# Will this change to a Trainium2 kernel pass its check?

The kernel runs 3 model parts in a row (nomic, lumina, bloom560) on the 8 cores of one Trainium2 chip. It is written with Tile and Bass and kept as a source tree under src/, which a build step joins into one file. The check builds it, runs it in the instruction-level simulator with the race detector on, and compares the outputs with a reference. The source before the change passes.

## The change

~~~diff
--- a/src/common/attention.py
+++ b/src/common/attention.py
@@ -1,6 +1,5 @@
 from typing import Any, Callable, NamedTuple
 from src.common.kinds import ACT, ALU, AX, BF, EXP_SET, F32, P
-LEAD = 1
 WARM = 4
 class Block(NamedTuple):
     q: Any
@@ -52,94 +51,97 @@
             self.free["score", slot] = self.maxima = self.pipe.mark("vector", best)
         return [lambda t=t, c=c: unit(t, c) for c in range(self.nk // self.chunk) for t in range(b.w // P)]
     def rows(self, i, b):
-        nc, pipe, n = self.nc, self.pipe, b.w // P
+        nc, pipe, n, ps = self.nc, self.pipe, b.w // P, self.mix[i % 2]
         low, made = self.low[:, i % 2, :n], self.maxima
         if not self.single:
             neg = self.neg[:, i % 2]
             pipe.wait("vector", made, self.free.get(("low", i % 2)))
             made = pipe.mark("vector", nc.vector.tensor_tensor(low, neg[:, 0, :n], neg[:, 1, :n], ALU.min))
-        pipe.wait("tensor", made)
-        slot, ps = self.next_st()
+        pipe.wait("tensor", made, self.free.get(("mix", i % 2)))
         for t in range(n):
             last = nc.tensor.matmul(ps[64:65, t * P : (t + 1) * P], low[:, t : t + 1], self.consts.ident, start=True, stop=True)
-        turned = self.free["low", i % 2] = pipe.mark("tensor", last)
+        self.turned = self.free["low", i % 2] = pipe.mark("tensor", last)
+    def copy_rows(self, i, b):
+        nc, pipe = self.nc, self.pipe
         engine = "vector" if self.single else "scalar"
         copy = nc.vector.tensor_copy if self.single else nc.scalar.copy
-        pipe.wait(engine, turned)
-        self.ready = self.free["st", slot] = pipe.mark(engine, copy(b.q[64:65, b.q0 : b.q0 + b.w], ps[64:65, : b.w]))
+        pipe.wait(engine, self.turned)
+        made = pipe.mark(engine, copy(b.q[64:65, b.q0 : b.q0 + b.w], self.mix[i % 2][64:65, : b.w]))
+        self.ready = self.free["mix", i % 2] = made
     def next_st(self):
         slot = self.n_st % 2
         self.n_st += 1
         self.pipe.wait("tensor", self.free.get(("st", slot)))
         return slot, self.st[slot]
-    def block(self, i, blocks, units):
-        nc, pipe, tiles, b = self.nc, self.pipe, self.nk // P, blocks[i]
-        mix, prob, slots = self.mix[i % 2], self.prob[i % 2], []
-        mine, later = units.get(i + 1, []), units.get(i + 2, [])
-        def scores(t):
-            slot, ps = self.next_st()
-            pipe.wait("tensor", self.ready)
-            one = nc.tensor.matmul(ps[:, : b.w], b.k[:, t * P : (t + 1) * P], b.q[:, b.q0 : b.q0 + b.w], start=True, stop=True)
-            slots.append((slot, pipe.mark("tensor", one)))
-        def take(these, n):
-            for _ in range(min(n, len(these))):
-                these.pop(0)()
-        def due(t):
-            n, steps = len(mine) + sum(taken), tiles - 2
-            return min(n, -(-(t + 1) * n // steps)) - sum(taken)
-        taken = []
-        scores(0)
-        scores(1)
-        for t in range(tiles):
-            slot, done = slots[t]
-            pipe.wait("scalar", done, self.free.get(("prob", i % 2)) if t == 0 else None)
-            made = pipe.mark("scalar", nc.scalar.activation(prob[:, t, : b.w], self.st[slot][:, : b.w], ACT.Exp, scale=self.scale))
-            self.free["st", slot] = made
-            if t == 1 and i:
-                self.inverse(i - 1, blocks[i - 1])
-            if t == 3 and i:
-                self.store(i - 1, blocks[i - 1])
-            if t == tiles - 1 and i + 1 < len(blocks):
-                self.rows(i + 1, blocks[i + 1])
-            if t + 2 < tiles:
-                scores(t + 2)
+    def scores_t(self, b, t):
+        slot, ps = self.next_st()
+        self.pipe.wait("tensor", self.ready)
+        one = self.nc.tensor.matmul(ps[:, : b.w], b.k[:, t * P : (t + 1) * P], b.q[:, b.q0 : b.q0 + b.w], start=True, stop=True)
+        self.waiting.append((slot, self.pipe.mark("tensor", one)))
+    def step(self, i, b, t, tiles):
+        nc, pipe, (slot, done) = self.nc, self.pipe, self.waiting.pop(0)
+        mix, prob = self.mix[i % 2], self.prob[i % 2]
+        pipe.wait("scalar", done, self.free.get(("prob", i % 2)) if t == 0 else None)
+        made = pipe.mark("scalar", nc.scalar.activation(prob[:, t, : b.w], self.st[slot][:, : b.w], ACT.Exp, scale=self.scale))
+        self.free["st", slot] = made
+        def add():
             pipe.wait("tensor", made, self.free.get(("mix", i % 2)) if t == 0 else None)
             last = nc.tensor.matmul(mix[:, : b.w], b.v(t), prob[:, t, : b.w], start=t == 0, stop=t == tiles - 1)
-            n = due(t)
-            take(mine, n)
-            taken.append(n)
-        self.free["prob", i % 2] = pipe.mark("tensor", last)
-        take(later, LEAD)
-    def inverse(self, i, b):
-        nc, pipe = self.nc, self.pipe
-        good, sums = halves(b.top)
+            if t == tiles - 1:
+                self.free["prob", i % 2] = pipe.mark("tensor", last)
+        return add
+    def end(self, i, b, part):
+        nc, pipe, (good, sums) = self.nc, self.pipe, halves(b.top)
         mix, inv = self.mix[i % 2], self.inv[i % 2]
-        pipe.wait("scalar", self.free["prob", i % 2], self.free.get(("inv", i % 2)))
-        pipe.wait("scalar", pipe.mark("scalar", nc.scalar.activation(inv[good, : b.w], mix[sums, : b.w], ACT.Ln)))
-        self.inverted = pipe.mark("scalar", nc.scalar.activation(inv[good, : b.w], inv[good, : b.w], ACT.Exp, scale=-1.0))
-    def store(self, i, b):
-        good, _ = halves(b.top)
-        self.pipe.wait("vector", self.inverted)
-        last = self.pipe.mark("vector", b.store(self.nc.vector, self.mix[i % 2][good, : b.w], self.inv[i % 2][good, : b.w]))
-        self.free["mix", i % 2] = self.free["inv", i % 2] = last
-        self.stored[id(b.home)] = (b.home, last)
+        if part == 0:
+            pipe.wait("scalar", self.free["prob", i % 2], self.free.get(("inv", i % 2)))
+            self.inverted = pipe.mark("scalar", nc.scalar.activation(inv[good, : b.w], mix[sums, : b.w], ACT.Ln))
+        elif part == 1:
+            pipe.wait("scalar", self.inverted)
+            self.inverted = pipe.mark("scalar", nc.scalar.activation(inv[good, : b.w], inv[good, : b.w], ACT.Exp, scale=-1.0))
+        else:
+            pipe.wait("vector", self.inverted)
+            last = pipe.mark("vector", b.store(nc.vector, mix[good, : b.w], inv[good, : b.w]))
+            self.free["mix", i % 2] = self.free["inv", i % 2] = last
+            self.stored[id(b.home)] = (b.home, last)
     def run(self, blocks, beside=()):
         self.nc.scalar.preload_act_table_set(EXP_SET)
         for _ in range(WARM):
             self.nc.tensor.matmul(self.mix[1][:], self.consts.ident, self.consts.low[:].rearrange("p m n -> p (m n)"), start=True, stop=True)
-        units = {i: self.score_units(i, b) for i, b in enumerate(blocks)}
-        first, beside = units.pop(0), list(beside)
+        tiles, turn_at, self.waiting = self.nk // P, self.nk // P // 2, []
+        first, beside = self.score_units(0, blocks[0]), list(beside)
         for n, unit in enumerate(first):
             unit()
             while len(beside) > (len(first) - 1 - n) // 2:
                 beside.pop(0)()
+        plan = []
+        for i in range(1, len(blocks)):
+            units = self.score_units(i, blocks[i])
+            last = tiles * (i - 1) + turn_at - 2
+            plan += [(last - (len(units) - 1 - n) * tiles // len(units), unit) for n, unit in enumerate(units)]
+        def take(g):
+            while plan and plan[0][0] <= g:
+                plan.pop(0)[1]()
         self.rows(0, blocks[0])
-        for _ in range(min(LEAD, len(units[1]))):
-            units[1].pop(0)()
-        for i in range(len(blocks)):
-            self.block(i, blocks, units)
-        self.inverse(i, blocks[i])
-        self.store(i, blocks[i])
+        self.copy_rows(0, blocks[0])
+        take(-1)
+        steps = [(i, b, t) for i, b in enumerate(blocks) for t in range(tiles)]
+        for _, b, t in steps[:2]:
+            self.scores_t(b, t)
+        for g, (i, b, t) in enumerate(steps):
+            add = self.step(i, b, t, tiles)
+            if i and t in (0, 2, 3):
+                self.end(i - 1, blocks[i - 1], (0, 2, 3).index(t))
+            if t == turn_at + 1 and i + 1 < len(blocks):
+                self.copy_rows(i + 1, blocks[i + 1])
+            if g + 2 < len(steps):
+                self.scores_t(*steps[g + 2][1:])
+            add()
+            take(g)
+            if t == turn_at and i + 1 < len(blocks):
+                self.rows(i + 1, blocks[i + 1])
+        for part in range(3):
+            self.end(i, b, part)
 def bufs(make, tag, nk, chunk, first, last):
     out = [make(f"{tag}_prob{i}", nk // P * 1024, first, last) for i in range(2)]
     out += [make(f"{tag}_inv{i}", 2048, first, last) for i in range(2)]
--- a/src/common/rope.py
+++ b/src/common/rope.py
@@ -29,12 +29,13 @@
                 self.nc.tensor.transpose(ps[:, r, :], self.wide[i][:, r0 + r, :], self.consts.ident)
             (copy or self.nc.vector.tensor_copy)(home[:, :, r0 : r0 + step], ps[:].rearrange("q r p -> q p r"))
         return self.tables[i]
-def turn(nc, arena, consts_turn, tag, raw, cos, sin, n):
+def turn(nc, arena, consts, tag, raw, cos, sin, n):
     ps = arena.bank("turn", [P, n])
-    nc.tensor.matmul(ps[:], consts_turn, raw, start=True, stop=True)
     a = arena.tile(tag + "_ta", [P, 512], BF, bufs=2)
     b = arena.tile(tag + "_tb", [P, 512], BF, bufs=2)
     nc.vector.tensor_tensor(a[:, :n], raw, cos, ALU.mult)
-    nc.vector.tensor_tensor(b[:, :n], ps[:], sin, ALU.mult)
-    return a[:, :n], b[:, :n]
+    nc.vector.tensor_tensor(b[:, :n], raw, sin, ALU.mult)
+    nc.tensor.matmul(ps[:], consts.ident, a[:, :n], start=True, stop=False)
+    nc.tensor.matmul(ps[:], consts.turn_half, b[:, :n], start=False, stop=True)
+    return ps
 
--- a/src/nomic/inputs.py
+++ b/src/nomic/inputs.py
@@ -7,12 +7,12 @@
     tiles = []
     for t in range(0, TILES, 2):
         pair = arena.tile(f"n_x{t}", [P, 2, DIM], BF)
-        stream.load(pair, [(pair[:], src[:, t : t + 2, :])], "scalar" if t % 4 else "sync")
+        stream.load(pair, [(pair[:], src[:, t : t + 2, :])])
         tiles += [pair[:, 0, :], pair[:, 1, :]]
     return tiles
 def load_heads(arena, stream, ins, keys):
     tiles = [arena.tile(f"n_w{k}", [P, CHUNKS, 192], BF) for k in keys]
-    return [stream.load(w, [(w[:], ins[f"nomic_w_{k}"].rearrange("(p c) n -> p c n", p=P))], "scalar") for k, w in zip(keys, tiles)]
+    return [stream.load(w, [(w[:], ins[f"nomic_w_{k}"].rearrange("(p c) n -> p c n", p=P))]) for k, w in zip(keys, tiles)]
 def turn_x(nc, arena, consts, tiles, xt, t):
     ps = arena.bank("xt", [P, CHUNKS, P], BF)
     for c in range(CHUNKS):
@@ -30,7 +30,7 @@
     nc.gpsimd.dma_start(out=rest[:], in_=x[bass.ds(pid * REST, REST), :])
     return main, rest
 def load_tables(arena, stream, ins):
-    return rope.load_tables(arena, stream, "n", ins["nomic_cos"], ins["nomic_sin"], TOKENS, "scalar")
+    return rope.load_tables(arena, stream, "n", ins["nomic_cos"], ins["nomic_sin"], TOKENS)
 def load_columns(nc, arena, ins):
     return vectors.Columns(nc, arena, "n_vec", [(k, ins["nomic_" + k]) for k in ("g_a", "b_a")])
 def load_rows(nc, arena, ins):
--- a/src/nomic/qkv.py
+++ b/src/nomic/qkv.py
@@ -30,11 +30,10 @@
         nc, (n0, w) = self.nc, SPANS[n]
         span = slice(n0, n0 + w)
         raw = self.raw[which, n][:, :w]
-        a, b = rope.turn(nc, self.arena, self.consts.turn_half, "n", raw, self.cos[:, span], self.sin[:, span], w)
+        ps = rope.turn(nc, self.arena, self.consts, "n", raw, self.cos[:, span], self.sin[:, span], w)
         homes = [x[0:64, span] for x in self.k] if which else [self.q[0][0:64, span], self.both[64:128, span]]
         for h, home in enumerate(homes):
-            rows = slice(64 * h, 64 * h + 64)
-            nc.vector.tensor_tensor(home, a[rows], b[rows], ALU.add)
+            nc.scalar.copy(home, ps[64 * h : 64 * h + 64])
     def shared_half(self):
         nc, high = self.nc, slice(64, 128)
         for at, lo, hi, n in ((128, 256, 768, 512), (0, 0, 128, 128)):
@@ -61,20 +60,18 @@
         def pick():
             for i in range(2):
                 nc.vector.tensor_scalar(self.pick[:, i, :], self.consts.ident, self.consts.mask[:, i : i + 1], None, ALU.mult)
-        side = {0: (lambda: select(0),), 3: (lambda: select(1),), 4: (pick,), 5: (lambda: select(2),)}
+        side = {0: (lambda: select(0),), 1: (lambda: select(1), lambda: base.widen(0)), 2: (lambda: base.widen(1), lambda: select(2)), 5: (pick,)}
         units = [(which, n) for which in (0, 1) for n in range(len(SPANS))]
         for u in range(len(units) + 2):
             for step in side.get(u, ()):
                 step()
             if u < len(units):
                 self.project(*units[u])
-            if u == 0:
-                base.widen(0)
+            if u == 1:
                 self.cos = base.turn(0, "tab")
-            if u == 1:
-                base.widen(1)
+                self.consts.finish()
+            if u == 2:
                 self.sin = base.turn(1, "tab")
-                self.consts.finish()
             if u == len(units):
                 self.shared_half()
             if u >= 2:
~~~

## Review

The change rewrites the attention loop and the rope turn. What do the first lines of src/common/attention.py show about tiles, banks, marks and waits?

~~~text
$ cat -n src/common/attention.py | sed -n '1,80p'
1	from typing import Any, Callable, NamedTuple
2	from src.common.kinds import ACT, ALU, AX, BF, EXP_SET, F32, P
3	LEAD = 1
4	WARM = 4
5	class Block(NamedTuple):
6	    q: Any
7	    k: Any
8	    v: Callable
9	    q0: int
10	    w: int
11	    top: bool
12	    store: Callable
13	    home: Any = None
14	def halves(top):
15	    low, high = slice(0, 64), slice(64, 128)
16	    return (low, high) if top else (high, low)
17	class Attention:
18	    def __init__(self, arena, pipe, consts, tag, nk, chunk, scale):
19	        self.nc, self.pipe, self.consts, self.nk, self.chunk, self.scale = arena.nc, pipe, consts, nk, chunk, scale
20	        self.score = [arena.bank(f"score{i}", [P, 1024]) for i in range(2)]
21	        self.st = [arena.bank(f"st{i}", [P, 512]) for i in range(2)]
22	        self.mix = [arena.bank(f"mix{i}", [P, 512]) for i in range(2)]
23	        self.prob = [arena.tile(f"{tag}_prob{i}", [P, nk // P, 512], BF) for i in range(2)]
24	        self.inv = [arena.tile(f"{tag}_inv{i}", [P, 512], F32) for i in range(2)]
25	        self.single = nk == chunk
26	        self.neg = None if self.single else arena.tile(tag + "_neg", [P, 2, nk // chunk, 4], F32)
27	        self.low = arena.tile(tag + "_low", [P, 2, 4], BF)
28	        self.free = {}
29	        self.n_score = self.n_st = 0
30	        self.stored = {}
31	    def tiles(self):
32	        all3 = ("tensor", "vector", "scalar")
33	        out = [(t, ("tensor", "vector")) for t in self.score] + [(t, ("tensor", "scalar")) for t in self.prob]
34	        out += [(t, all3) for t in self.st]
35	        out += [(t, all3) for t in self.mix] + [(t, ("vector", "scalar")) for t in self.inv]
36	        out += [] if self.single else [(self.neg, ("vector",))]
37	        return out + [(self.low, ("tensor", "vector")), (self.consts.low, ("tensor",))]
38	    def score_units(self, i, b):
39	        def unit(t, c):
40	            slot = self.n_score % 2
41	            self.n_score += 1
42	            ps = self.score[slot]
43	            self.pipe.wait("tensor", self.free.get(("score", slot)))
44	            for j in range(0, self.chunk, 512):
45	                n, k0 = min(512, self.chunk - j), c * self.chunk + j
46	                last = self.nc.tensor.matmul(
47	                    ps[:, j : j + n], b.q[:, b.q0 + t * P : b.q0 + (t + 1) * P], b.k[:, k0 : k0 + n], start=True, stop=True
48	                )
49	            self.pipe.wait("vector", self.pipe.mark("tensor", last), self.free.get(("low", i % 2)) if self.single else None)
50	            out = self.low[:, i % 2, t : t + 1] if self.single else self.neg[:, i % 2, c, t : t + 1]
51	            best = self.nc.vector.reduce_max(out, ps[:, : self.chunk], AX.X, negate=True)
52	            self.free["score", slot] = self.maxima = self.pipe.mark("vector", best)
53	        return [lambda t=t, c=c: unit(t, c) for c in range(self.nk // self.chunk) for t in range(b.w // P)]
54	    def rows(self, i, b):
55	        nc, pipe, n = self.nc, self.pipe, b.w // P
56	        low, made = self.low[:, i % 2, :n], self.maxima
57	        if not self.single:
58	            neg = self.neg[:, i % 2]
59	            pipe.wait("vector", made, self.free.get(("low", i % 2)))
60	            made = pipe.mark("vector", nc.vector.tensor_tensor(low, neg[:, 0, :n], neg[:, 1, :n], ALU.min))
61	        pipe.wait("tensor", made)
62	        slot, ps = self.next_st()
63	        for t in range(n):
64	            last = nc.tensor.matmul(ps[64:65, t * P : (t + 1) * P], low[:, t : t + 1], self.consts.ident, start=True, stop=True)
65	        turned = self.free["low", i % 2] = pipe.mark("tensor", last)
66	        engine = "vector" if self.single else "scalar"
67	        copy = nc.vector.tensor_copy if self.single else nc.scalar.copy
68	        pipe.wait(engine, turned)
69	        self.ready = self.free["st", slot] = pipe.mark(engine, copy(b.q[64:65, b.q0 : b.q0 + b.w], ps[64:65, : b.w]))
70	    def next_st(self):
71	        slot = self.n_st % 2
72	        self.n_st += 1
73	        self.pipe.wait("tensor", self.free.get(("st", slot)))
74	        return slot, self.st[slot]
75	    def block(self, i, blocks, units):
76	        nc, pipe, tiles, b = self.nc, self.pipe, self.nk // P, blocks[i]
77	        mix, prob, slots = self.mix[i % 2], self.prob[i % 2], []
78	        mine, later = units.get(i + 1, []), units.get(i + 2, [])
79	        def scores(t):
80	            slot, ps = self.next_st()
~~~

These lines showed two score, st and mix banks, the wait on ("low", i % 2) in rows, and rows taking an st slot before the change. What do the rest of the old block loop and bufs show about order and buffers?

~~~text
$ cat -n src/common/attention.py | sed -n '80,159p'
80	            slot, ps = self.next_st()
81	            pipe.wait("tensor", self.ready)
82	            one = nc.tensor.matmul(ps[:, : b.w], b.k[:, t * P : (t + 1) * P], b.q[:, b.q0 : b.q0 + b.w], start=True, stop=True)
83	            slots.append((slot, pipe.mark("tensor", one)))
84	        def take(these, n):
85	            for _ in range(min(n, len(these))):
86	                these.pop(0)()
87	        def due(t):
88	            n, steps = len(mine) + sum(taken), tiles - 2
89	            return min(n, -(-(t + 1) * n // steps)) - sum(taken)
90	        taken = []
91	        scores(0)
92	        scores(1)
93	        for t in range(tiles):
94	            slot, done = slots[t]
95	            pipe.wait("scalar", done, self.free.get(("prob", i % 2)) if t == 0 else None)
96	            made = pipe.mark("scalar", nc.scalar.activation(prob[:, t, : b.w], self.st[slot][:, : b.w], ACT.Exp, scale=self.scale))
97	            self.free["st", slot] = made
98	            if t == 1 and i:
99	                self.inverse(i - 1, blocks[i - 1])
100	            if t == 3 and i:
101	                self.store(i - 1, blocks[i - 1])
102	            if t == tiles - 1 and i + 1 < len(blocks):
103	                self.rows(i + 1, blocks[i + 1])
104	            if t + 2 < tiles:
105	                scores(t + 2)
106	            pipe.wait("tensor", made, self.free.get(("mix", i % 2)) if t == 0 else None)
107	            last = nc.tensor.matmul(mix[:, : b.w], b.v(t), prob[:, t, : b.w], start=t == 0, stop=t == tiles - 1)
108	            n = due(t)
109	            take(mine, n)
110	            taken.append(n)
111	        self.free["prob", i % 2] = pipe.mark("tensor", last)
112	        take(later, LEAD)
113	    def inverse(self, i, b):
114	        nc, pipe = self.nc, self.pipe
115	        good, sums = halves(b.top)
116	        mix, inv = self.mix[i % 2], self.inv[i % 2]
117	        pipe.wait("scalar", self.free["prob", i % 2], self.free.get(("inv", i % 2)))
118	        pipe.wait("scalar", pipe.mark("scalar", nc.scalar.activation(inv[good, : b.w], mix[sums, : b.w], ACT.Ln)))
119	        self.inverted = pipe.mark("scalar", nc.scalar.activation(inv[good, : b.w], inv[good, : b.w], ACT.Exp, scale=-1.0))
120	    def store(self, i, b):
121	        good, _ = halves(b.top)
122	        self.pipe.wait("vector", self.inverted)
123	        last = self.pipe.mark("vector", b.store(self.nc.vector, self.mix[i % 2][good, : b.w], self.inv[i % 2][good, : b.w]))
124	        self.free["mix", i % 2] = self.free["inv", i % 2] = last
125	        self.stored[id(b.home)] = (b.home, last)
126	    def run(self, blocks, beside=()):
127	        self.nc.scalar.preload_act_table_set(EXP_SET)
128	        for _ in range(WARM):
129	            self.nc.tensor.matmul(self.mix[1][:], self.consts.ident, self.consts.low[:].rearrange("p m n -> p (m n)"), start=True, stop=True)
130	        units = {i: self.score_units(i, b) for i, b in enumerate(blocks)}
131	        first, beside = units.pop(0), list(beside)
132	        for n, unit in enumerate(first):
133	            unit()
134	            while len(beside) > (len(first) - 1 - n) // 2:
135	                beside.pop(0)()
136	        self.rows(0, blocks[0])
137	        for _ in range(min(LEAD, len(units[1]))):
138	            units[1].pop(0)()
139	        for i in range(len(blocks)):
140	            self.block(i, blocks, units)
141	        self.inverse(i, blocks[i])
142	        self.store(i, blocks[i])
143	def bufs(make, tag, nk, chunk, first, last):
144	    out = [make(f"{tag}_prob{i}", nk // P * 1024, first, last) for i in range(2)]
145	    out += [make(f"{tag}_inv{i}", 2048, first, last) for i in range(2)]
146	    out += [] if nk == chunk else [make(tag + "_neg", 8 * (nk // chunk) * 4, first, last)]
147	    return out + [make(tag + "_low", 16, first, last)]
~~~

The first read printed the Block fields; where blocks are built was not shown. Which files in src build Block or Attention, use bufs, rope.turn, LEAD, turn_half or finish?

~~~text
$ grep -rnE 'Block\(|Attention\(|bufs\(|\.turn\(|LEAD|turn_half|finish\(|\.inverse\(|\.run\(|def turn|class Pipe' src
src/bloom560/inputs.py:52:        self.vecs = self.columns.turn(consts, "b_vec")
src/bloom560/plan.py:40:    *norm_bufs(Buf, "b_ln1", CHUNKS, TOKENS, "b.in", "b.in"),
src/bloom560/plan.py:41:    *norm_bufs(Buf, "b_ln2", CHUNKS, TOKENS, "b.mix", "b.mix"),
src/bloom560/cache.py:16:    def turn(self, nc, consts, half, bank):
src/schedule.py:65:        heads.run(tiles, raw, tables)
src/schedule.py:73:        n_cols, l_vecs = n_cols.turn(consts), l_vecs.turn(consts)
src/schedule.py:94:        glu.run(nc, arena, "n", "n_glu", x1t[:].unsqueeze(1), blocks, len(blocks), [(acc, slice(0, n_config.MAIN), 1)], n_config.DIM, hooks=hooks)
src/schedule.py:116:            q, k, v = heads.run(tc)
src/schedule.py:126:        cache.turn(nc, consts, 0, "kt")
src/schedule.py:128:        x2, both = l_mix.run(nc, arena, consts, total, gate_a, y, ahead.scale_m, ahead.mod)
src/schedule.py:137:            n_out.append(Gather(tc, "n_out_1", rest.finish(n_rows)))
src/schedule.py:146:        turn_keys = lambda: cache.turn(nc, consts, 1, "kt2")
src/common/norm.py:29:def row_bufs(make, tag, first, last):
src/common/norm.py:55:def norm_bufs(make, tag, chunks, n, first, last):
src/common/pipe.py:2:class Pipe:
src/common/consts.py:33:        self.ident, self.turn_half, self.turn_pair, self.head_mean = (low[:, i, :] for i in range(4))
src/common/consts.py:42:    def finish(self):
src/common/rope.py:23:    def turn(self, i, bank="vec", copy=None):
src/common/rope.py:32:def turn(nc, arena, consts_turn, tag, raw, cos, sin, n):
src/common/vectors.py:18:    def turn(self, consts, bank="vec"):
src/common/attention.py:3:LEAD = 1
src/common/attention.py:5:class Block(NamedTuple):
src/common/attention.py:99:                self.inverse(i - 1, blocks[i - 1])
src/common/attention.py:112:        take(later, LEAD)
src/common/attention.py:137:        for _ in range(min(LEAD, len(units[1]))):
src/common/attention.py:141:        self.inverse(i, blocks[i])
src/common/attention.py:143:def bufs(make, tag, nk, chunk, first, last):
src/common/glu.py:53:def bufs(make, tag, n, lag, first, last):
src/nomic/mix.py:17:def turned(nc, arena, consts, tag, hat, cols):
src/nomic/inputs.py:16:def turn_x(nc, arena, consts, tiles, xt, t):
src/nomic/plan.py:27:    *attention.bufs(Buf, "n", TOKENS, KEY_CHUNK, "n.att", "n.att"),
src/nomic/plan.py:35:    *glu.bufs(Buf, "n", MAIN, 1, "n.ffn", "n.ffn2"),
src/nomic/plan.py:36:    *row_bufs(Buf, "n_ln", "n.mix", "n.ln2"),
src/nomic/plan.py:45:    *row_bufs(Buf, "nr_ln", "n.mix", "l.ffn"),
src/nomic/rest.py:10:    def turned(self, cols, rows):
src/nomic/rest.py:41:    def finish(self, rows):
src/nomic/attend.py:26:    att = Attention(arena, pipe, consts, "n", TOKENS, KEY_CHUNK, SCALE)
src/nomic/attend.py:27:    own = [Block(q[0], k[0], lambda t: v[:, t, 0, :], q0, w, True, _own_store(send[0], q0, w), send[0]) for q0, w in QUERY_BLOCKS]
src/nomic/attend.py:28:    both = [Block(q[1], k[1], lambda t: v[:, t, 1, :], q0, w, False, _shared_store(send[1], q0, consts.mask), send[1]) for q0, w in SHARED_BLOCKS]
src/nomic/attend.py:31:        att.run(own + both, [lambda g=g: heads.values(att, g) for g in range(-(-TILES // 4))])
(52 lines in all)
~~~

The first read did not show the callers of the changed rope turn. What does src/nomic/qkv.py show about engines, bank use and the order of units?

~~~text
$ cat -n src/nomic/qkv.py | sed -n '1,80p'
1	from src.common import project, rope
2	from src.common.kinds import ALU, BF, P
3	from src.nomic import inputs
4	from src.nomic.config import CHUNKS, HALF, TILES, TOKENS
5	SPANS = ((0, 512), (512, 512), (1024, 256))
6	class Heads:
7	    def __init__(self, nc, arena, consts):
8	        self.nc, self.arena, self.consts = nc, arena, consts
9	        self.xt = arena.tile("n_xt", [P, CHUNKS, TOKENS], BF)
10	        self.sel = arena.tile("n_wsel", [P, 3, CHUNKS, 128], BF)
11	        self.k = [arena.tile(f"n_k{i}", [P, TOKENS], BF) for i in range(2)]
12	        self.q = [arena.tile("n_q0", [P, TOKENS], BF), arena.tile("n_q1", [P, HALF], BF)]
13	        self.both = arena.tile("n_qall", [P, TOKENS], BF)
14	        for tile in self.q + self.k:
15	            nc.gpsimd.memset(tile[64:128, :], 0.0)
16	        for tile in self.k:
17	            nc.gpsimd.memset(tile[64:65, :], 1.0)
18	        self.v = arena.tile("n_v", [P, TILES, 2, 128], BF)
19	        nc.gpsimd.memset(self.v[:, :, 0, 64:128], 1.0)
20	        nc.gpsimd.memset(self.v[:, :, 1, 0:64], 1.0)
21	        self.pick = arena.tile("n_pick", [P, 2, P], BF)
22	        self.raw = {}
23	    def project(self, which, n):
24	        nc, (n0, w) = self.nc, SPANS[n]
25	        ps = self.arena.bank("qk", [P, w])
26	        project.accumulate(nc, ps[:], ((self.sel[:, which, c, :], self.xt[:, c, n0 : n0 + w]) for c in range(CHUNKS)))
27	        self.raw[which, n] = self.arena.tile("n_raw", [P, 512], BF, bufs=4)
28	        nc.scalar.copy(self.raw[which, n][:, :w], ps[:])
29	    def rotate(self, which, n):
30	        nc, (n0, w) = self.nc, SPANS[n]
31	        span = slice(n0, n0 + w)
32	        raw = self.raw[which, n][:, :w]
33	        a, b = rope.turn(nc, self.arena, self.consts.turn_half, "n", raw, self.cos[:, span], self.sin[:, span], w)
34	        homes = [x[0:64, span] for x in self.k] if which else [self.q[0][0:64, span], self.both[64:128, span]]
35	        for h, home in enumerate(homes):
36	            rows = slice(64 * h, 64 * h + 64)
37	            nc.vector.tensor_tensor(home, a[rows], b[rows], ALU.add)
38	    def shared_half(self):
39	        nc, high = self.nc, slice(64, 128)
40	        for at, lo, hi, n in ((128, 256, 768, 512), (0, 0, 128, 128)):
41	            ps = self.arena.bank("qk", [64, n])
42	            for i, first in enumerate((lo, hi)):
43	                nc.tensor.matmul(ps[:], self.pick[high, i, high], self.both[high, first : first + n], start=i == 0, stop=i == 1)
44	            nc.scalar.copy(self.q[1][0:64, at : at + n], ps[:])
45	    def values(self, att, g):
46	        nc, pipe, t0, slot = self.nc, att.pipe, 4 * g, g % 2
47	        n, ps = min(4, TILES - t0), att.mix[slot][:].rearrange("p (t n) -> p t n", n=P)
48	        pipe.wait("tensor", att.free.get(("mix", slot)))
49	        for t in range(n):
50	            tok = slice((t0 + t) * P, (t0 + t + 1) * P)
51	            last = project.accumulate(nc, ps[:, t, :], ((self.xt[:, c, tok], self.sel[:, 2, c, :]) for c in range(CHUNKS)))
52	        pipe.wait("scalar", pipe.mark("tensor", last))
53	        nc.scalar.copy(self.v[:, t0 : t0 + n, 0, 0:64], ps[:, :n, 0:64])
54	        att.free["mix", slot] = pipe.mark("scalar", nc.scalar.copy(self.v[:, t0 : t0 + n, 1, 64:128], ps[:, :n, 64:128]))
55	    def run(self, tiles, raw, tables):
56	        nc = self.nc
57	        for t in range(TILES):
58	            inputs.turn_x(nc, self.arena, self.consts, tiles, self.xt, t)
59	        select = lambda i: inputs.select_heads(nc, self.consts, raw, self.sel, i)
60	        base = rope.Tables(nc, self.arena, self.consts, "n", tables)
61	        def pick():
62	            for i in range(2):
63	                nc.vector.tensor_scalar(self.pick[:, i, :], self.consts.ident, self.consts.mask[:, i : i + 1], None, ALU.mult)
64	        side = {0: (lambda: select(0),), 3: (lambda: select(1),), 4: (pick,), 5: (lambda: select(2),)}
65	        units = [(which, n) for which in (0, 1) for n in range(len(SPANS))]
66	        for u in range(len(units) + 2):
67	            for step in side.get(u, ()):
68	                step()
69	            if u < len(units):
70	                self.project(*units[u])
71	            if u == 0:
72	                base.widen(0)
73	                self.cos = base.turn(0, "tab")
74	            if u == 1:
75	                base.widen(1)
76	                self.sin = base.turn(1, "tab")
77	                self.consts.finish()
78	            if u == len(units):
79	                self.shared_half()
80	            if u >= 2:
~~~

The first read did not show rope. What does src/common/rope.py show about widen, the table turn and the streams?

~~~text
$ cat -n src/common/rope.py | sed -n '1,45p'
1	from src.common.kinds import ALU, BF, P
2	def load_tables(arena, stream, tag, cos, sin, tokens, queue="sync"):
3	    out = []
4	    for key, src in (("cos", cos), ("sin", sin)):
5	        nat = arena.tile(f"{tag}_{key}_nat", [P, tokens // P, 32], BF)
6	        out.append(stream.load(nat, [(nat[:], src.rearrange("(p r) e -> p r e", p=P))], queue))
7	    return out
8	class Tables:
9	    def __init__(self, nc, arena, consts, tag, nat, pairs=False):
10	        self.nc, self.arena, self.consts, self.tag, self.nat, self.pairs = nc, arena, consts, tag, nat, pairs
11	        self.near = nat[0].shape[1]
12	        self.wide = [arena.tile(f"{tag}_{key}_wide", [P, self.near, P], BF) for key in ("cos", "sin")]
13	        self.tables = [arena.tile(f"{tag}_{key}", [P, self.near * P], BF) for key in ("cos", "sin")]
14	    def widen(self, i, h=None):
15	        nc, nat, near = self.nc, self.nat[i], self.near
16	        cut = self.wide[i][:] if h is None else self.wide[i][:, :, 64 * h : 64 * h + 64]
17	        if self.pairs:
18	            dst = cut.rearrange("p t (e r) -> p t e r", r=2)
19	            nc.scalar.copy(dst, nat[:].unsqueeze(3).to_broadcast([P, near, 32, 2]))
20	        else:
21	            dst = cut.rearrange("p t (r e) -> p t r e", e=32)
22	            nc.scalar.copy(dst, nat[:].unsqueeze(2).to_broadcast([P, near, dst.shape[2], 32]))
23	    def turn(self, i, bank="vec", copy=None):
24	        home = self.tables[i][:].rearrange("q (p r) -> q p r", r=self.near)
25	        step = self.near if self.near <= 8 else self.near // 2
26	        for r0 in range(0, self.near, step):
27	            ps = self.arena.bank(bank, [P, step, P], BF)
28	            for r in range(step):
29	                self.nc.tensor.transpose(ps[:, r, :], self.wide[i][:, r0 + r, :], self.consts.ident)
30	            (copy or self.nc.vector.tensor_copy)(home[:, :, r0 : r0 + step], ps[:].rearrange("q r p -> q p r"))
31	        return self.tables[i]
32	def turn(nc, arena, consts_turn, tag, raw, cos, sin, n):
33	    ps = arena.bank("turn", [P, n])
34	    nc.tensor.matmul(ps[:], consts_turn, raw, start=True, stop=True)
35	    a = arena.tile(tag + "_ta", [P, 512], BF, bufs=2)
36	    b = arena.tile(tag + "_tb", [P, 512], BF, bufs=2)
37	    nc.vector.tensor_tensor(a[:, :n], raw, cos, ALU.mult)
38	    nc.vector.tensor_tensor(b[:, :n], ps[:], sin, ALU.mult)
39	    return a[:, :n], b[:, :n]
~~~

The reads showed the duplicated 32-column tables and the old turn; the wide pattern was cut at 40 of 52 lines, so the callers are still incomplete. Which lines use turn_half, rope.turn, Attention, Block or att.run?

~~~text
$ grep -rnE 'rope\.|turn_half|Attention\(|Block\(|att\.run|\.finish\(|\.mix\[|\.free\[|next_st|"turn"|"tab"|"qk"' src
src/schedule.py:137:            n_out.append(Gather(tc, "n_out_1", rest.finish(n_rows)))
src/banks.py:5:    "xt": Banks(0, 1, 4), "tab": Banks(6, 1, 2), "qk": Banks(2, 1, 2), "turn": Banks(4, 1, 2), "vec": Banks(6, 1, 1), "mod": Banks(7, 1, 1),
src/banks.py:6:    **{f"{key}{i}": Banks(at, 1, 1) for key, places in (("ms", (0, 1)), ("qk", (2, 3, 6, 7)), ("turn", (4, 5)))
src/common/consts.py:33:        self.ident, self.turn_half, self.turn_pair, self.head_mean = (low[:, i, :] for i in range(4))
src/common/rope.py:33:    ps = arena.bank("turn", [P, n])
src/common/attention.py:5:class Block(NamedTuple):
src/common/attention.py:52:            self.free["score", slot] = self.maxima = self.pipe.mark("vector", best)
src/common/attention.py:62:        slot, ps = self.next_st()
src/common/attention.py:65:        turned = self.free["low", i % 2] = pipe.mark("tensor", last)
src/common/attention.py:69:        self.ready = self.free["st", slot] = pipe.mark(engine, copy(b.q[64:65, b.q0 : b.q0 + b.w], ps[64:65, : b.w]))
src/common/attention.py:70:    def next_st(self):
src/common/attention.py:77:        mix, prob, slots = self.mix[i % 2], self.prob[i % 2], []
src/common/attention.py:80:            slot, ps = self.next_st()
src/common/attention.py:97:            self.free["st", slot] = made
src/common/attention.py:111:        self.free["prob", i % 2] = pipe.mark("tensor", last)
src/common/attention.py:116:        mix, inv = self.mix[i % 2], self.inv[i % 2]
src/common/attention.py:117:        pipe.wait("scalar", self.free["prob", i % 2], self.free.get(("inv", i % 2)))
src/common/attention.py:123:        last = self.pipe.mark("vector", b.store(self.nc.vector, self.mix[i % 2][good, : b.w], self.inv[i % 2][good, : b.w]))
src/common/attention.py:124:        self.free["mix", i % 2] = self.free["inv", i % 2] = last
src/common/attention.py:129:            self.nc.tensor.matmul(self.mix[1][:], self.consts.ident, self.consts.low[:].rearrange("p m n -> p (m n)"), start=True, stop=True)
src/nomic/inputs.py:33:    return rope.load_tables(arena, stream, "n", ins["nomic_cos"], ins["nomic_sin"], TOKENS, "scalar")
src/nomic/attend.py:26:    att = Attention(arena, pipe, consts, "n", TOKENS, KEY_CHUNK, SCALE)
src/nomic/attend.py:27:    own = [Block(q[0], k[0], lambda t: v[:, t, 0, :], q0, w, True, _own_store(send[0], q0, w), send[0]) for q0, w in QUERY_BLOCKS]
src/nomic/attend.py:28:    both = [Block(q[1], k[1], lambda t: v[:, t, 1, :], q0, w, False, _shared_store(send[1], q0, consts.mask), send[1]) for q0, w in SHARED_BLOCKS]
src/nomic/attend.py:31:        att.run(own + both, [lambda g=g: heads.values(att, g) for g in range(-(-TILES // 4))])
src/nomic/qkv.py:25:        ps = self.arena.bank("qk", [P, w])
src/nomic/qkv.py:33:        a, b = rope.turn(nc, self.arena, self.consts.turn_half, "n", raw, self.cos[:, span], self.sin[:, span], w)
src/nomic/qkv.py:41:            ps = self.arena.bank("qk", [64, n])
src/nomic/qkv.py:47:        n, ps = min(4, TILES - t0), att.mix[slot][:].rearrange("p (t n) -> p t n", n=P)
src/nomic/qkv.py:54:        att.free["mix", slot] = pipe.mark("scalar", nc.scalar.copy(self.v[:, t0 : t0 + n, 1, 64:128], ps[:, :n, 64:128]))
src/nomic/qkv.py:60:        base = rope.Tables(nc, self.arena, self.consts, "n", tables)
src/nomic/qkv.py:73:                self.cos = base.turn(0, "tab")
src/nomic/qkv.py:76:                self.sin = base.turn(1, "tab")
src/nomic/qkv.py:77:                self.consts.finish()
src/lumina/tables.py:4:GAINS = ("q", "k", "qk")
src/lumina/tables.py:6:    return rope.load_tables(arena, stream, "l", ins["lumina_cos"], ins["lumina_sin"], TOKENS)
src/lumina/tables.py:10:        self.base, self.out = rope.Tables(nc, arena, consts, "l", nat, pairs=True), {}
src/lumina/plan.py:32:    *[Buf(f"l_{k}_{g}", TOKENS * 2, "n.ffn2", "l.qkv") for k in ("cos", "sin") for g in ("q", "k", "qk")],
src/lumina/plan.py:36:    *[Buf(f"l_{k}{h}", TOKENS * 2, "l.qkv", "l.att") for k in "qk" for h in range(HEADS)],
src/lumina/attend.py:12:    att = Attention(arena, pipe, consts, "l", TOKENS, TOKENS, SCALE)
(47 lines in all)
~~~

The old run order was shown, and blocks are joined in src/nomic/attend.py. What are the query blocks and their stores there?

~~~text
$ cat -n src/nomic/attend.py | sed -n '1,60p'
1	from src.common import exchange
2	from src.common.attention import Attention, Block, halves
3	from src.common.kinds import ALU, BF, P
4	from src.nomic.config import BLOCK, KEY_CHUNK, MAIN, QUERY_BLOCKS, REST, SCALE, SHARED_BLOCKS, TILES, TOKENS
5	def _own_store(send, q0, w):
6	    n = REST if q0 < 256 else MAIN
7	    if q0 < 256:
8	        out = send[:, q0 // REST : (q0 + w) // REST, MAIN:BLOCK]
9	    else:
10	        out = send[:, (q0 - 256) // MAIN : (q0 - 256 + w) // MAIN, 0:MAIN]
11	    cut = lambda x: x.rearrange("p (s n) -> p s n", n=n)
12	    return lambda vector, mix, inv: vector.tensor_tensor(out, cut(mix), cut(inv), ALU.mult)
13	def _shared_store(send, q0, mask):
14	    n, cols = (REST, slice(MAIN, BLOCK)) if q0 == 0 else (MAIN, slice(0, MAIN))
15	    good, _ = halves(False)
16	    cut = lambda x: x.rearrange("p (s n) -> p s n", n=n)
17	    def store(vector, mix, inv):
18	        for half in range(2):
19	            out, keep = send[good, 4 * half : 4 * half + 4, cols], mask[good, half : half + 1]
20	            last = vector.scalar_tensor_tensor(out, cut(mix), keep, cut(inv), ALU.mult, ALU.mult)
21	        return last
22	    return store
23	def attend(nc, tc, arena, pipe, consts, heads):
24	    q, k, v = heads.q, heads.k, heads.v
25	    send = [arena.tile("n_send0", [64, 8, BLOCK], BF), arena.tile("n_send1", [P, 8, BLOCK], BF)]
26	    att = Attention(arena, pipe, consts, "n", TOKENS, KEY_CHUNK, SCALE)
27	    own = [Block(q[0], k[0], lambda t: v[:, t, 0, :], q0, w, True, _own_store(send[0], q0, w), send[0]) for q0, w in QUERY_BLOCKS]
28	    both = [Block(q[1], k[1], lambda t: v[:, t, 1, :], q0, w, False, _shared_store(send[1], q0, consts.mask), send[1]) for q0, w in SHARED_BLOCKS]
29	    pipe.begin()
30	    with tc.tile_critical(name="n_att", done=pipe.done):
31	        att.run(own + both, [lambda g=g: heads.values(att, g) for g in range(-(-TILES // 4))])
32	        pipe.close(att.tiles() + [(v, ("tensor", "scalar")), (consts.mask, ("vector",)), *[(x, ("tensor", "scalar")) for x in q],
33	                                  *[(x, ("tensor",)) for x in [*k, heads.xt, heads.sel]]], att.stored.values())
34	    recv = arena.tile("n_recv", [P, 8, BLOCK], BF)
35	    exchange.all_to_all(tc, [[(recv[0:64], send[0][:]), (recv[64:128], send[1][64:128])]], "R p S n -> S p R n")
36	    return recv
~~~

The attention read left constants open. Which values do the TOKENS, KEY_CHUNK, QUERY_BLOCKS and SHARED_BLOCKS names have in each config?

~~~text
$ grep -rnE '^(TOKENS|TILES|KEY_CHUNK|QUERY_BLOCKS|SHARED_BLOCKS|HALF|SCALE|MAIN|REST|CHUNKS|DIM|KEYS|HEADS?|CONTEXT)\b.*=|_BLOCKS =' src
src/bloom560/config.py:1:TOKENS, DIM, CHUNKS = 16, 1024, 8
src/bloom560/config.py:2:HEADS, PAST, PARTS = 2, 512, 4
src/bloom560/config.py:6:SCALE, EPS = 0.125, 1e-5
src/bloom560/cache.py:4:HALF = TOKENS // 2
src/common/glu.py:3:TILES = WIDE // P
src/nomic/config.py:1:TOKENS, DIM, HIDDEN = 1280, 768, 3072
src/nomic/config.py:2:CHUNKS, TILES, HID_TILES = DIM // 128, TOKENS // 128, HIDDEN // 128
src/nomic/config.py:4:MAIN, REST = 128, 32
src/nomic/config.py:6:SCALE, EPS = 0.125, 1e-5
src/nomic/config.py:7:QUERY_BLOCKS = ((256, 512), (768, 512), (0, 256))
src/nomic/config.py:8:HALF = 640
src/nomic/config.py:9:SHARED_BLOCKS = ((128, 512), (0, 128))
src/nomic/config.py:10:KEY_CHUNK = 640
src/lumina/config.py:1:TOKENS, HALF_DIM, DIM, HIDDEN = 1024, 768, 1536, 4096
src/lumina/config.py:2:CHUNKS, HALF_CHUNKS, TILES = DIM // 128, HALF_DIM // 128, TOKENS // 128
src/lumina/config.py:3:HEADS, COLS = 3, 192
src/lumina/config.py:5:SCALE, EPS = 0.125, 1e-6
src/lumina/config.py:6:QUERY_BLOCKS = (((0, 512), (512, 512)), ((0, 512), (512, 256), (768, 256)), ((0, 512), (512, 512)))
src/lumina/qkv.py:5:TILES = ((1, "k"), (0, "q"), (2, "qk"))
~~~

Pipe was placed in src/common/pipe.py by the first grep, not yet read. How do mark and wait set semaphores?

~~~text
$ cat -n src/common/pipe.py | sed -n '1,60p'
1	ENGINES = ("tensor", "vector", "scalar")
2	class Pipe:
3	    def __init__(self, tc, name):
4	        self.nc = tc.nc
5	        self.sems = {e: tc.alloc_semaphore(f"{name}_{e}") for e in ENGINES}
6	        self.begin()
7	    def begin(self):
8	        self.count = dict.fromkeys(ENGINES, 0)
9	        self.seen = {e: dict.fromkeys(ENGINES, 0) for e in ENGINES}
10	        self.done = {}
11	    def mark(self, engine, inst):
12	        inst.then_inc(self.sems[engine], 1)
13	        self.count[engine] += 1
14	        return engine, self.count[engine]
15	    def wait(self, engine, *marks):
16	        for mark in marks:
17	            if mark is not None and self.seen[engine][mark[0]] < mark[1]:
18	                getattr(self.nc, engine).wait_ge(self.sems[mark[0]], mark[1])
19	                self.seen[engine][mark[0]] = mark[1]
20	    def close(self, tiles, early=()):
21	        for engine in ENGINES:
22	            mine = [tile[:] for tile, engines in tiles if engine in engines]
23	            if self.count[engine]:
24	                self.done[(self.sems[engine], self.count[engine])] = mine
25	        for tile, (engine, count) in early:
26	            self.done.setdefault((self.sems[engine], count), []).append(tile[:])
~~~

The grep showed turn_half and finish in src/common/consts.py lines 33 and 42. What does finish write, and which engine reads or writes the constants?

~~~text
$ cat -n src/common/consts.py | sed -n '1,70p'
1	import numpy as np
2	import concourse.bass as bass
3	from src.common.arena import Buf
4	from src.common.kinds import BF, F32, P
5	def _tables():
6	    eye = np.eye(P, dtype=np.float32)
7	    half = np.zeros((P, P), np.float32)
8	    pair = np.zeros((P, P), np.float32)
9	    heads = np.zeros((P, P), np.float32)
10	    for h in (0, 64):
11	        for i in range(32):
12	            half[h + 32 + i, h + i], half[h + i, h + 32 + i] = -1, 1
13	            pair[h + 2 * i + 1, h + 2 * i], pair[h + 2 * i, h + 2 * i + 1] = -1, 1
14	        heads[h : h + 64, h : h + 64] = 1 / 64
15	    return np.stack([eye, half, pair, heads], axis=1)
16	BUFS = [
17	    Buf("c_f32", 4 * P * 4, "n.in", "b.ffn"),
18	    Buf("c_bf", 4 * P * 2, "n.in", "b.ffn"),
19	    Buf("c_mask", 8, "n.in", "b.ffn"),
20	    Buf("c_ones_f", P * 4, "n.in", "b.ffn"),
21	    Buf("c_ones_b", P * 2, "n.in", "b.ffn"),
22	]
23	class Consts:
24	    def __init__(self, nc, arena):
25	        table = nc.inline_tensor(_tables(), name="const_mats")
26	        self.nc = nc
27	        mats = self.mats = arena.tile("c_f32", [P, 4, P], F32)
28	        low = self.low = arena.tile("c_bf", [P, 4, P], BF)
29	        nc.scalar.dma_start(out=mats[:, 0, :], in_=table[:, 0, :])
30	        nc.gpsimd.dma_start(out=mats[:, 1:, :], in_=table[:, 1:, :])
31	        nc.vector.tensor_copy(low[:, 0, :], mats[:, 0, :])
32	        self.ident_f = mats[:, 0, :]
33	        self.ident, self.turn_half, self.turn_pair, self.head_mean = (low[:, i, :] for i in range(4))
34	        masks = nc.inline_tensor(np.array([[1 - r % 2, r % 2] for r in range(8)], np.float32), name="const_mask")
35	        self.mask = arena.tile("c_mask", [P, 2], F32)
36	        self.pid = nc.gpsimd.partition_id()
37	        nc.gpsimd.dma_start(out=self.mask[:], in_=masks[bass.ds(self.pid, 1), :].squeeze(0).partition_broadcast(P))
38	        self.ones_f = arena.tile("c_ones_f", [P, P], F32)
39	        self.ones_b = arena.tile("c_ones_b", [P, P], BF)
40	        nc.vector.memset(self.ones_f[:], 1.0)
41	        nc.vector.memset(self.ones_b[:], 1.0)
42	    def finish(self):
43	        self.nc.vector.tensor_copy(self.low[:, 1:, :], self.mats[:, 1:, :])
~~~

Shown: nomic has 10 key tiles and two-chunk maxima, separate q tiles for own and shared blocks, and pipe semaphores with one incrementing engine each. Open hazards: rows now in mix banks, early copy into q row 64, plan order, engine order in Heads.run. Lumina builds Attention with TOKENS as chunk at src/lumina/attend.py line 12. Which q and k tiles do its blocks share, and what stores read the mix bank?

~~~text
$ cat -n src/lumina/attend.py | sed -n '1,50p'
1	from src.common import exchange
2	from src.common.attention import Attention, Block, halves
3	from src.common.kinds import ALU, BF, P
4	from src.lumina.config import BLOCK, HEADS, QUERY_BLOCKS, SCALE, TOKENS
5	def _store(send, top, q0, w):
6	    good, _ = halves(top)
7	    out = send[good, q0 // BLOCK : (q0 + w) // BLOCK, :]
8	    cut = lambda x: x.rearrange("p (s n) -> p s n", n=BLOCK)
9	    return lambda vector, mix, inv: vector.tensor_tensor(out, cut(mix), cut(inv), ALU.mult)
10	def attend(nc, tc, arena, pipe, consts, q, k, v):
11	    send = [arena.tile(f"l_send{h}", [P if h == 1 else 64, 8, BLOCK], BF) for h in range(HEADS)]
12	    att = Attention(arena, pipe, consts, "l", TOKENS, TOKENS, SCALE)
13	    blocks = [
14	        Block(q[h], k[h], lambda t, h=h: v[:, t, h, :], q0, w, h != 1, _store(send[h], h != 1, q0, w), send[h])
15	        for h in (2, 0, 1) for q0, w in QUERY_BLOCKS[h]
16	    ]
17	    pipe.begin()
18	    with tc.tile_critical(name="l_att", done=pipe.done):
19	        att.run(blocks)
20	        pipe.close(att.tiles() + [(v, ("tensor",)), *[(t, ("tensor", "vector")) for t in q], *[(t, ("tensor",)) for t in k]],
21	                   att.stored.values())
22	    recv = [arena.tile(f"l_recv{i}", [P if i == 0 else 64, 8, BLOCK], BF) for i in range(2)]
23	    groups = [[(recv[1][:], send[2][:])], [(recv[0][0:64], send[0][:]), (recv[0][64:128], send[1][64:128])]]
24	    return recv, exchange.all_to_all(tc, groups, "R p S n -> S p R n")
~~~

Shown: lumina blocks use distinct q spans. What result does the check give for the changed kernel?

## Verdict

1. The row matmuls move from an st bank to mix[(i+1)%2], the bank of block i-1. The store at t=3 precedes rows at t=5 (nomic, 10 tiles) or t=4 (lumina, 8 tiles); rows waits for ("mix", i%2), set by that store or by values (qkv.py 54). The first add of block i+1 waits for the row copy.
2. The copy into q row 64 now precedes the remaining scores of block i. QUERY_BLOCKS and SHARED_BLOCKS give each block its own span or q tile, and turned follows the score matmuls of that span.
3. Units of block i+1 end at tiles*i+turn_at-2, before rows at tiles*i+turn_at. A later maxima mark only waits longer. The copy at step 6 or 5 precedes the next block's first scores at step 8 or 6.
4. Pipe gives each semaphore one incrementing engine, and each wait names a mark already traced. The last tensor, scalar and vector accesses are marked before close.
5. Heads.run: both tables and finish precede rotate at u=2, select(1) precedes u=3, pick precedes shared_half. The sin table repeats every 32 rows, so multiplying before turn_half is equal. Raw, ta, tb and turn slots are read before reuse.
6. Rounding of the rotated q and k likely stays within tolerance; this weighs most and was not closed by a line.

Forecast: passes.

## The check

~~~text
tile_stack_nomic_lumina_bloom560.py: 45 modules, 1878 lines
Relative error of output 0 in the simulator: 3.917e-03
Relative error of output 1 in the simulator: 4.542e-03
Relative error of output 2 in the simulator: 5.939e-03
1 passed
~~~

## What the pass rests on

The check passed, with relative errors 3.917e-03, 4.542e-03 and 5.939e-03. In rows, the tensor wait on ("mix", i % 2) is new, since rows left the st banks. Does the race detector object when that one wait is gone?

The wait on ("mix", i % 2) in rows guards the mix bank against its earlier readers. In nomic, values(att, 2) fills columns 0 to 255 of mix0 and two scalar copies read them, row 64 included. rows(0) then writes mix0[64:65]. Without the wait, the tensor wait left in rows names the vector minimum, which does not follow the scalar copies of values(att, 2). The write should race with those reads. In lumina, the store of block 4 reads mix0[64:128] and rows(6) is likely exposed too.

~~~diff
--- a/src/common/attention.py
+++ b/src/common/attention.py
@@ -57,7 +57,7 @@
             neg = self.neg[:, i % 2]
             pipe.wait("vector", made, self.free.get(("low", i % 2)))
             made = pipe.mark("vector", nc.vector.tensor_tensor(low, neg[:, 0, :n], neg[:, 1, :n], ALU.min))
-        pipe.wait("tensor", made, self.free.get(("mix", i % 2)))
+        pipe.wait("tensor", made)
         for t in range(n):
             last = nc.tensor.matmul(ps[64:65, t * P : (t + 1) * P], low[:, t : t + 1], self.consts.ident, start=True, stop=True)
         self.turned = self.free["low", i % 2] = pipe.mark("tensor", last)
~~~

Likely a data race: RaceCondition on the PSUM bank of mix0 in the nomic attention, between the row matmul of rows(0) on the tensor engine and a scalar copy of values(att, 2) that reads it.

~~~text
tile_stack_nomic_lumina_bloom560.py: 45 modules, 1878 lines
E   concourse.bass_interp.WorkerRaceCondition: Worker process crashed during simulation: 1 (exit code 1), 2 (exit code 1), 3 (exit code 1), 4 (exit code 1), 5 (exit code 1), 6 (exit code 1), 7 (exit code 1), 8 (exit code 1)
E   Worker 1 raised bass_rust.PsumBankConflict: PSUM bank conflict (core 0): PE WRITE(mix0_523) and the earlier Activation READ(mix0_523) both use PSUM bank 6, partitions 64-95, and nothing orders them: the earlier instruction is Activation instruction #37 and engine PE is only synchronized with Activation instructions through #33. Two engines may not access one 2048-byte PSUM bank within the same 32-partition quadrant at the same time, reads included and whether or not their bytes overlap (here partitions 0-127 on Activation and 64-64 on PE): the bank is one single-ported RAM per partition and the hardware does not arbitrate. On trn2 the NEFF runs to completion and NRT reports TRAINIUM_NC_ERROR_TYPE_PSUM_COLLISION (NRT_EXEC_COMPLETED_WITH_ERR, code 1004), a colliding read can return corrupted data and a colliding Activation or DVE write is mostly dropped; measured for every pairing of a PE write, an Activation read or write and a DVE read or write in one block, clean across quadrants and across banks. Order the two with a semaphore wait, or put them on different banks. (neuron-cc's 
E   Prior Instruction I-640 : ACT TensorCopy out=[dt.bfloat16@n_v_245_set+2240:[[2560, 128], [256, 2], [1, 64]]] in=[dt.float32@mix0_523_set+64:[[512, 128], [128, 2], [1, 64]]]  update:S[att_scalar]++1 layer=timed_kernel/n_att
E   Current Instruction I-649 :  PE Matmult wait:S[load8]>=16 out=[dt.float32@mix0_523_set+32768:[[512, 1], [1, 128]]] in=[dt.bfloat16@c_bf_103_set:[[512, 128], [1, 128]], dt.bfloat16@n_low_530_set:[[8, 128], [1, 1]]] start_tensor_calc=True stop_tensor_calc=True tile_size=(128, 32) tile_position=(0, 64)  layer=timed_kernel/n_att
E   Prior READ AP: PhysicalAccessPattern(ap=[[512, 128], [128, 2], [1, 64]], offset=64, dtype=dt.float32, dynamic_ap_info=None, memref='mix0_523', memsetref='mix0_523_set', shape_register=None, bass_ap=None)
E   Current WRITE AP: PhysicalAccessPattern(ap=[[512, 1], [1, 128]], offset=32768, dtype=dt.float32, dynamic_ap_info=None, memref='mix0_523', memsetref='mix0_523_set', shape_register=None, bass_ap=None)
E   Prior Instruction Traceback:
E     File "test_sim_stack_nomic_lumina_bloom560.py", line 1161, in test_tile_stack_nomic_lumina_bloom560
E       _rtest()
E     File "test_sim_stack_nomic_lumina_bloom560.py", line 867, in test_tile_stack_nomic_lumina_bloom560
E       _ret = tile_stack_nomic_lumina_bloom560_kernel(tc, ins, outs)
E     File "src/main.py:17, in tile_stack_nomic_lumina_bloom560_kernel
E       schedule__run(tc, ins, outs)
E     File "src/schedule.py:49, in schedule__run
E       schedule___layers(nc, tc, arena, stream, consts, common_pipe__Pipe(tc, "att"), ins, outs, tiles)
E     File "src/schedule.py:71, in schedule___layers
E       recv = nomic_attend__attend(nc, tc, arena, pipe, consts, heads)
E     File "src/nomic/attend.py:31, in nomic_attend__attend
E       att.run(own + both, [lambda g=g: heads.values(att, g) for g in range(-(-nomic_config__TILES // 4))])
E     File "src/common/attention.py:116, in run
E       beside.pop(0)()
E     File "src/nomic/attend.py:31, in <lambda>
E       att.run(own + both, [lambda g=g: heads.values(att, g) for g in range(-(-nomic_config__TILES // 4))])
E     File "src/nomic/qkv.py:53, in values
E       att.free["mix", slot] = pipe.mark("scalar", nc.scalar.copy(self.v[:, t0 : t0 + n, 1, 64:128], ps[:, :n, 64:128]))
E   Current Instruction Traceback:
E     File "test_sim_stack_nomic_lumina_bloom560.py", line 1161, in test_tile_stack_nomic_lumina_bloom560
E       _rtest()
E     File "test_sim_stack_nomic_lumina_bloom560.py", line 867, in test_tile_stack_nomic_lumina_bloom560
E       _ret = tile_stack_nomic_lumina_bloom560_kernel(tc, ins, outs)
E     File "src/main.py:17, in tile_stack_nomic_lumina_bloom560_kernel
E       schedule__run(tc, ins, outs)
E     File "src/schedule.py:49, in schedule__run
E       schedule___layers(nc, tc, arena, stream, consts, common_pipe__Pipe(tc, "att"), ins, outs, tiles)
E     File "src/schedule.py:71, in schedule___layers
E       recv = nomic_attend__attend(nc, tc, arena, pipe, consts, heads)
E     File "src/nomic/attend.py:31, in nomic_attend__attend
E       att.run(own + both, [lambda g=g: heads.values(att, g) for g in range(-(-nomic_config__TILES // 4))])
E     File "src/common/attention.py:125, in run
E       self.rows(0, blocks[0])
E     File "src/common/attention.py:62, in rows
E       last = nc.tensor.matmul(ps[64:65, t * common_kinds__P : (t + 1) * common_kinds__P], low[:, t : t + 1], self.consts.ident, start=True, stop=True)
E   (The other workers' errors are in this exception's `raised`, and on stderr.)
1 failed
~~~

## Why

In src/common/attention.py the change moves the row matmuls from an st bank to mix[i % 2]. Before rows(0) in nomic, values in src/nomic/qkv.py has filled mix0 and scalar copies read it; the last copy's mark is stored in free["mix", slot]. The tensor wait on that mark in rows orders the two. With just that wait removed, the check failed with PsumBankConflict on the forecast pair: PE was synchronized with Activation through #33, while the reading copy was #37. The runs do not isolate this wait in lumina, the moved row copy, the rope turn or the queue changes.

In the versions that passed, the row matmuls waited for the last reader recorded for their bank, if any, through next_st before the change and through ("mix", i % 2) after it; without the latter, the check failed.

Read before the verdict: src/common/attention.py:1-80, src/common/attention.py:80-159, src/nomic/qkv.py:1-80, src/common/rope.py:1-45, src/nomic/attend.py:1-60, src/common/pipe.py:1-60, src/common/consts.py:1-70, src/lumina/attend.py:1-50.
